# Will this change to a Trainium2 kernel pass its check?

The kernel runs 3 model parts in a row (vith, minicpm2, bitnet) on the 8 cores of one Trainium2 chip. It is written with Tile and Bass and kept as a source tree under src/, which a build step joins into one file. The check builds it, runs it in the instruction-level simulator with the race detector on, and compares the outputs with a reference. The source before the change passes.

## The change

~~~diff
--- a/src/schedule.py
+++ b/src/schedule.py
@@ -27,12 +27,12 @@
 def _vith(k, stream):
     k.stage = "v_qkv"
     weave(k, "v_qkv0", v_qkv.run(k, V0), (stream.beside(6), 0, 1))
-    weave(k, "v_qkv1", v_qkv.run(k, V1), (stream.beside(6), 0, 1))
+    weave(k, "v_qkv1", v_qkv.run(k, V1), (stream.beside(5), 0, 1))
     weave(k, "m_tables", m_tables.turn(k))
     weave(k, "b_tables", b_tables.build(k))
     k.stage = "v_attn"
     mixed = {}
-    weave(k, "v_attn", v_attention.run(k, mixed), (stream.beside(8, 2), 0, 1), (warm(k, banks.SUM, 10, 1), 0, 1), (by(3, v_oproj.run(k, V0, mixed=mixed)), 7, 1))
+    weave(k, "v_attn", v_attention.run(k, mixed), (stream.beside(10), 0, 1), (warm(k, banks.SUM, 10, 1), 0, 1), (by(3, v_oproj.run(k, V0, mixed=mixed)), 7, 1))
     v_oproj.share(k, V0)
     weave(k, "v_oproj1", v_oproj.run(k, V1, banks=banks.HIGH))
     v_oproj.share(k, V1)
@@ -42,11 +42,11 @@
     weave(k, "v_norm1", b_cache.turns(k, keys), (v_norms.second(k, V1), 2, 1), (m_mlp.clear(k), 7, 1))
     v_norms.share(k, V1)
     k.stage = "v_mlp"
-    weave(k, "v_up0", v_mlp.up(k, V0), (stream.beside(6), 0, 1))
-    weave(k, "v_down0", v_mlp.down(k, V0), (stream.beside(5), 0, 1))
+    weave(k, "v_up0", v_mlp.up(k, V0), (stream.beside(3), 0, 1))
+    weave(k, "v_down0", v_mlp.down(k, V0))
     v_oproj.share(k, V0)
     weave(k, "v_up1", v_mlp.up(k, V1, banks=banks.HIGH[:2]))
-    weave(k, "v_down1", v_mlp.down(k, V1, every=5), (_v0_to_m(k), 1, 1), (stream.beside(4), 0, 1))
+    weave(k, "v_down1", v_mlp.down(k, V1, every=5), (_v0_to_m(k), 1, 1), (stream.beside(3), 0, 1))
     m_norms.share(k, A)
     m_norms.share(k, B)
     v_oproj.share(k, V1)
@@ -70,12 +70,12 @@
     m_norms.share(k, A)
     weave(k, "v_rows1", v_output.turn(k, V1, banks.TURNS))
     v_output.store(k, V1)
-    weave(k, "m_gatea", m_mlp.gate_up(k, A, every=12, lag=1), (m_attention.run(k, B, (2,)), 0, 1), (stream.beside(5), 0, 1))
+    weave(k, "m_gatea", m_mlp.gate_up(k, A, every=12, lag=1), (m_attention.run(k, B, (2,)), 0, 1), (stream.beside(6, 2), 0, 1))
     weave(k, "m_downa", m_mlp.down(k, A))
     m_oproj.share(k, A)
     weave(k, "m_oprojb", m_oproj.run(k, B, banks=banks.HIGH))
     m_oproj.share(k, B)
-    weave(k, "m_qkvc", m_qkv.run(k, C))
+    weave(k, "m_qkvc", m_qkv.run(k, C), (stream.beside(5, 2), 0, 1))
     k.stage = "m_c"
     weave(k, "b_first", _a_to_bitnet(k), (warm(k, 0, 2, 2), 0, 1))
     b_norms.share(k)
@@ -85,10 +85,10 @@
     yield from b_norms.first(k, k.dve.count)
 def _bitnet(k, stream):
     k.stage = "b_attn"
-    weave(k, "b_qkv", b_qkv.run(k), (stream.beside(5, 3, "dve"), 0, 1), (b_norms.keep_input(k), 0, 1))
+    weave(k, "b_qkv", b_qkv.run(k), (b_norms.keep_input(k), 0, 1))
     b_qkv.share(k)
     b_norms.slices(k)
-    weave(k, "m_attnc1", m_attention.run(k, C, (1,)), (warm(k, 0, 4, 2), 0, 1))
+    weave(k, "m_attnc1", m_attention.run(k, C, (1,)), (stream.beside(6, 2), 0, 1), (warm(k, 0, 4, 2), 0, 1))
     m_output.store(k, A)
     weave(k, "b_rope", b_rope.run(k), (warm(k, 3, 2, 2), 0, 1))
     weave(k, "m_norm2b", m_norms.second(k, B), (warm(k, 0, 2, 2), 0, 1))
~~~

## Review

The diff changes the arguments of stream.beside in several weave lines of src/schedule.py, drops it from v_down0 and b_qkv, and adds it to m_qkvc and m_attnc1. Where is beside defined, and which lines of src/ call or hold the stream object?

~~~text
$ grep -rnE 'stream|beside' src
src/main.py:6:from src.common.stream import Stream
src/minicpm2/plan.py:3:from src.common.stream import Load
src/schedule.py:9:def _start(k, stream):
src/schedule.py:14:    stream.now(3)
src/schedule.py:27:def _vith(k, stream):
src/schedule.py:29:    weave(k, "v_qkv0", v_qkv.run(k, V0), (stream.beside(6), 0, 1))
src/schedule.py:30:    weave(k, "v_qkv1", v_qkv.run(k, V1), (stream.beside(6), 0, 1))
src/schedule.py:35:    weave(k, "v_attn", v_attention.run(k, mixed), (stream.beside(8, 2), 0, 1), (warm(k, banks.SUM, 10, 1), 0, 1), (by(3, v_oproj.run(k, V0, mixed=mixed)), 7, 1))
src/schedule.py:45:    weave(k, "v_up0", v_mlp.up(k, V0), (stream.beside(6), 0, 1))
src/schedule.py:46:    weave(k, "v_down0", v_mlp.down(k, V0), (stream.beside(5), 0, 1))
src/schedule.py:49:    weave(k, "v_down1", v_mlp.down(k, V1, every=5), (_v0_to_m(k), 1, 1), (stream.beside(4), 0, 1))
src/schedule.py:60:def _minicpm2(k, stream):
src/schedule.py:63:    weave(k, "m_attna", m_attention.run(k, A), (m_qkv.run(k, B), 0, 1), (stream.beside(8, 2), 0, 1), (v_output.turn(k, V0, (2, 2)), 0, 1))
src/schedule.py:73:    weave(k, "m_gatea", m_mlp.gate_up(k, A, every=12, lag=1), (m_attention.run(k, B, (2,)), 0, 1), (stream.beside(5), 0, 1))
src/schedule.py:86:def _bitnet(k, stream):
src/schedule.py:88:    weave(k, "b_qkv", b_qkv.run(k), (stream.beside(5, 3, "dve"), 0, 1), (b_norms.keep_input(k), 0, 1))
src/schedule.py:100:    weave(k, "m_attnc2", m_attention.run(k, C, (2,)), (m_mlp.gate_up(k, B, 0, 2, every=12), 0, 1), (stream.beside(10, 4), 3, 1))
src/schedule.py:114:    weave(k, "b_gate", b_mlp.gate(k), (stream.beside(8, 4, "dve"), 0, 1))
src/schedule.py:132:def run(k, stream):
src/schedule.py:134:    _start(k, stream)
src/schedule.py:135:    _vith(k, stream)
src/schedule.py:136:    _minicpm2(k, stream)
src/schedule.py:137:    _bitnet(k, stream)
src/common/stream.py:39:    def beside(self, count, each=1, behind="pe"):
src/vith/plan.py:3:from src.common.stream import Load
src/bitnet/plan.py:3:from src.common.stream import Load
~~~

The grep places beside at src/common/stream.py line 39, with Load imported by three plan.py files, and lists the weave lines that pass it. How does beside pick the next load, what does each load wait for, and what do count, each and behind mean?

~~~text
$ cat -n src/common/stream.py | sed -n '1,60p'
1	from src.common.section import section
2	RING = 6
3	class Load:
4	    def __init__(self, name, src, stage, view=lambda t: t[:], cut=1):
5	        self.name, self.src, self.stage, self.view, self.cut = name, src, stage, view, cut
6	    def pieces(self):
7	        return [(self, i) for i in range(self.cut)]
8	    def operands(self, k, i):
9	        dst, src = self.view(k.sb[self.name]), self.src(k)
10	        if self.cut == 1:
11	            return dst, src
12	        n = dst.shape[1]
13	        lo, hi = i * n // self.cut, (i + 1) * n // self.cut
14	        return dst[:, lo:hi], src[:, lo:hi]
15	class Stream:
16	    def __init__(self, k, loads, stages):
17	        self.k, self.stages = k, stages
18	        self.queue = [piece for load in loads for piece in load.pieces()]
19	        self.issued, self.counts = 0, {}
20	        self.ring = [k.tc.alloc_semaphore(f"load{i}") for i in range(RING)]
21	    def _issue(self):
22	        k, (load, i) = self.k, self.queue.pop(0)
23	        assert self.stages.index(load.stage) <= self.stages.index(k.stage), f"{load.name} is not due in {k.stage}"
24	        if self.counts.get("section") is not k.done:
25	            self.counts = {"section": k.done}
26	        slot = self.issued % RING
27	        sem, before = self.ring[slot], self.counts.get(slot, 0)
28	        if before:
29	            k.nc.sync.wait_ge(sem, before)
30	        dst, src = load.operands(k, i)
31	        k.nc.sync.dma_start(dst, src).then_inc(sem, 16)
32	        self.counts[slot] = before + 16
33	        k.done.setdefault((sem, before + 16), []).append(k.sb[load.name][:])
34	        self.issued += 1
35	    def now(self, count):
36	        for _ in range(count):
37	            with section(self.k, f"load_{self.issued}"):
38	                self._issue()
39	    def beside(self, count, each=1, behind="pe"):
40	        k = self.k
41	        line = getattr(k, behind)
42	        while not line.count:
43	            yield
44	        while count > 0:
45	            k.nc.sync.wait_ge(line.sem, line.count)
46	            for _ in range(min(each, count)):
47	                self._issue()
48	            count -= each
49	            yield
~~~

The grep showed beside only in src/schedule.py outside its definition. In which order do the phases of src/schedule.py follow each other from line 60 to line 137, and which later lines take loads?

~~~text
$ cat -n src/schedule.py | sed -n '60,138p'
60	def _minicpm2(k, stream):
61	    k.stage = "m_ab"
62	    weave(k, "m_qkva", warm(k, 3, 1, 8), (m_qkv.run(k, A), 0, 1), (m_norms.keep_input(k, A), 0, 1))
63	    weave(k, "m_attna", m_attention.run(k, A), (m_qkv.run(k, B), 0, 1), (stream.beside(8, 2), 0, 1), (v_output.turn(k, V0, (2, 2)), 0, 1))
64	    v_output.store(k, V0)
65	    weave(k, "m_oproja", m_oproj.run(k, A))
66	    m_oproj.share(k, A)
67	    weave(k, "m_firstc", _v1_to_m(k), (m_norms.keep_input(k, B), 3, 1))
68	    m_norms.share(k, C)
69	    weave(k, "m_attnb01", m_attention.run(k, B, (0, 1)), (m_norms.second(k, A), 3, 1), (m_norms.keep_input(k, C), 1, 1), (warm(k, 0, 6, 2), 0, 1))
70	    m_norms.share(k, A)
71	    weave(k, "v_rows1", v_output.turn(k, V1, banks.TURNS))
72	    v_output.store(k, V1)
73	    weave(k, "m_gatea", m_mlp.gate_up(k, A, every=12, lag=1), (m_attention.run(k, B, (2,)), 0, 1), (stream.beside(5), 0, 1))
74	    weave(k, "m_downa", m_mlp.down(k, A))
75	    m_oproj.share(k, A)
76	    weave(k, "m_oprojb", m_oproj.run(k, B, banks=banks.HIGH))
77	    m_oproj.share(k, B)
78	    weave(k, "m_qkvc", m_qkv.run(k, C))
79	    k.stage = "m_c"
80	    weave(k, "b_first", _a_to_bitnet(k), (warm(k, 0, 2, 2), 0, 1))
81	    b_norms.share(k)
82	    weave(k, "m_attnc0", m_attention.run(k, C, (0,)), (m_output.turn(k, A, (1, 2)), 0, 1), (warm(k, 0, 4, 2), 0, 1))
83	def _a_to_bitnet(k):
84	    yield from m_output.finish(k, A)
85	    yield from b_norms.first(k, k.dve.count)
86	def _bitnet(k, stream):
87	    k.stage = "b_attn"
88	    weave(k, "b_qkv", b_qkv.run(k), (stream.beside(5, 3, "dve"), 0, 1), (b_norms.keep_input(k), 0, 1))
89	    b_qkv.share(k)
90	    b_norms.slices(k)
91	    weave(k, "m_attnc1", m_attention.run(k, C, (1,)), (warm(k, 0, 4, 2), 0, 1))
92	    m_output.store(k, A)
93	    weave(k, "b_rope", b_rope.run(k), (warm(k, 3, 2, 2), 0, 1))
94	    weave(k, "m_norm2b", m_norms.second(k, B), (warm(k, 0, 2, 2), 0, 1))
95	    m_norms.share(k, B)
96	    weave(k, "b_scores", b_scores.run(k, banks.B_KEYS, banks.B_ROWS, banks.B_BACK), (warm(k, 0, 2, 2), 0, 1))
97	    weave(k, "b_mix", b_mix.run(k))
98	    b_mix.share(k)
99	    k.stage = "b_oproj"
100	    weave(k, "m_attnc2", m_attention.run(k, C, (2,)), (m_mlp.gate_up(k, B, 0, 2, every=12), 0, 1), (stream.beside(10, 4), 3, 1))
101	    weave(k, "m_oprojc", m_oproj.run(k, C, banks=banks.WIDE))
102	    m_oproj.share(k, C)
103	    weave(k, "b_oproj", b_oproj.run(k))
104	    b_oproj.share(k)
105	    weave(k, "m_gateb1", m_mlp.gate_up(k, B, 2, 4, every=12))
106	    weave(k, "m_downb", m_mlp.down(k, B, banks=banks.WIDE))
107	    m_oproj.share(k, B)
108	    k.stage = "b_mlp"
109	    weave(k, "b_norm2", b_norms.second(k), (warm(k, 0, 2, 2), 0, 1))
110	    b_norms.share(k)
111	    weave(k, "m_norm2c", m_norms.second(k, C), (warm(k, 0, 2, 2), 0, 1))
112	    m_norms.share(k, C)
113	    weave(k, "warm_b_gate", warm(k, 3, 1, 8))
114	    weave(k, "b_gate", b_mlp.gate(k), (stream.beside(8, 4, "dve"), 0, 1))
115	    weave(k, "m_finb", m_output.finish(k, B))
116	    weave(k, "b_up", b_mlp.up(k), (m_output.turn(k, B, (2, 7)), 1, 1))
117	    b_mlp.share(k)
118	    m_output.store(k, B)
119	    v_output.to_dram(k)
120	    m_output.to_dram(k, A, B)
121	    k.stage = "tail"
122	    weave(k, "m_gatec", m_mlp.gate_up(k, C, every=12))
123	    for first in (True, False):
124	        weave(k, f"m_downc{first}", m_mlp.down(k, C, banks=(0, 1, 3), half=first))
125	        m_mlp.share_half(k, C, first)
126	    weave(k, "b_down", b_down.run(k))
127	    b_down.store(k)
128	    for first in (True, False):
129	        weave(k, f"m_finc{first}", m_output.finish(k, C, half=first))
130	        weave(k, f"m_rowsc{first}", m_output.turn(k, C, banks.TURNS, half=first))
131	        m_output.store_last(k, C, half=first)
132	def run(k, stream):
133	    k.stage = "start"
134	    _start(k, stream)
135	    _vith(k, stream)
136	    _minicpm2(k, stream)
137	    _bitnet(k, stream)
~~~

The reads showed that stream.py issues pieces in strict queue order, asserts the stage of each piece and waits for one engine count; schedule.py lines 60 to 137 gave the later phases. Which Load entries fill the queue, in which order, with which stages and cuts, and where is Stream built?

~~~text
$ grep -rnE 'Load\(|Stream\(|loads|LOADS|STAGES|cut=|def weave' src
src/main.py:8:from src.schedule import STAGES, run
src/main.py:15:    arena = Arena(nc, consts.ENTRIES + vectors.ENTRIES + norm.ENTRIES + vith.ENTRIES + minicpm2.ENTRIES + bitnet.ENTRIES, STAGES)
src/main.py:20:        run(k, Stream(k, vith.LOADS + bitnet.KEYS + minicpm2.LOADS + bitnet.LOADS, STAGES))
src/minicpm2/plan.py:63:LOADS = [
src/minicpm2/plan.py:64:    Load("m_wqkv", _tiles("minicpm2_w_q", cols=slice(0, 128)), "v_qkv", _part(0, 128)),
src/minicpm2/plan.py:65:    Load("m_wqkv", _tiles("minicpm2_w_k"), "v_qkv", _part(128, 192)),
src/minicpm2/plan.py:66:    Load("m_wqkv", _tiles("minicpm2_w_q", cols=slice(128, 192)), "v_qkv", _part(192, 256)),
src/minicpm2/plan.py:67:    Load("m_wqkv", _tiles("minicpm2_w_v"), "v_qkv", _part(256, 320)),
src/minicpm2/plan.py:68:    Load("m_wo01", lambda k: k.ins["minicpm2_w_o"][0:128, :], "v_attn"),
src/minicpm2/plan.py:69:    Load("m_wo2", lambda k: k.ins["minicpm2_w_o"][128:192, :], "v_attn", lambda t: t[0:64, :]),
src/minicpm2/plan.py:70:    Load("m_wgate", _tiles("minicpm2_w_gate"), "v_attn", cut=4),
src/minicpm2/plan.py:71:    Load("m_wup", _tiles("minicpm2_w_up"), "v_attn", cut=4),
src/minicpm2/plan.py:72:    Load("m_wdown", lambda k: k.ins["minicpm2_w_down"][0:384, :].rearrange("(t p) m -> p t m", p=128), "v_attn", lambda t: t[:, 0:3, :], cut=3),
src/minicpm2/plan.py:73:    Load("m_wdown", lambda k: k.ins["minicpm2_w_down"][384:480, :], "v_attn", lambda t: t[32:128, 3, :]),
src/schedule.py:8:STAGES = ["start", "v_qkv", "v_attn", "v_mlp", "m_ab", "m_c", "b_attn", "b_oproj", "b_mlp", "tail", "end"]
src/common/section.py:33:def weave(k, name, main, *others):
src/common/stream.py:4:    def __init__(self, name, src, stage, view=lambda t: t[:], cut=1):
src/common/stream.py:16:    def __init__(self, k, loads, stages):
src/common/stream.py:18:        self.queue = [piece for load in loads for piece in load.pieces()]
src/vith/plan.py:47:LOADS = [
src/vith/plan.py:48:    Load("v_wv", _perm("vith_w_v"), "start"),
src/vith/plan.py:49:    Load("v_wq", _perm("vith_w_q"), "start"),
src/vith/plan.py:50:    Load("v_wk", _perm("vith_w_k"), "start"),
src/vith/plan.py:51:    Load("v_wo", _rows("vith_w_o", DIM), "start"),
src/vith/plan.py:52:    Load("v_wup", _rows("vith_w_up"), "start", cut=5),
src/vith/plan.py:53:    Load("v_wdown", _rows("vith_w_down"), "start", cut=5),
src/bitnet/plan.py:56:KEYS = [Load("b_kraw", _pairs("bitnet_k_past"), "v_qkv", cut=6)]
src/bitnet/plan.py:57:LOADS = [
src/bitnet/plan.py:58:    Load("b_wqkv", _tiles("bitnet_w_q"), "m_ab", _part(0, Q_COLS), cut=5),
src/bitnet/plan.py:59:    Load("b_wqkv", _tiles("bitnet_w_k"), "m_ab", _part(Q_COLS, KV_END)),
src/bitnet/plan.py:60:    Load("b_wqkv", _tiles("bitnet_w_v"), "m_ab", _part(KV_END, QKV)),
src/bitnet/plan.py:61:    Load("b_v", _pairs("bitnet_v_past"), "m_ab", cut=6),
src/bitnet/plan.py:62:    Load("b_wo", _tiles("bitnet_w_o"), "b_attn", cut=5),
src/bitnet/plan.py:63:    Load("b_wgate", _tiles("bitnet_w_gate"), "b_oproj", cut=5),
src/bitnet/plan.py:64:    Load("b_wup", _tiles("bitnet_w_up"), "b_oproj", cut=5),
src/bitnet/plan.py:65:    Load("b_wdown", _tiles("bitnet_w_down", HID), "b_mlp", cut=8),
~~~

The grep gave the list: plan.py files of vith, bitnet and minicpm2 cut 14, 6, 18 and 36 pieces, joined at src/main.py line 20, 74 in total, while the new counts add to 73; two hazards are the last b_wdown piece and b_wo written behind pe. How does weave run its generators?

~~~text
$ cat -n src/common/section.py | sed -n '1,80p'
1	from contextlib import contextmanager
2	SETS = 3
3	class Line:
4	    def __init__(self, tc, name):
5	        self.sem, self.count = tc.alloc_semaphore(name), 0
6	    def mark(self, inst):
7	        inst.then_inc(self.sem, 1)
8	        self.count += 1
9	        return self.count
10	def wait(engine, line, count):
11	    if count:
12	        engine.wait_ge(line.sem, count)
13	class Lines:
14	    def __init__(self, tc):
15	        self.sets = [{n: Line(tc, f"{n}{i}") for n in ("pe", "act", "dve", "pool")} for i in range(SETS)]
16	        self.turn = 0
17	    def next(self):
18	        self.turn += 1
19	        lines = self.sets[self.turn % SETS]
20	        for line in lines.values():
21	            line.count = 0
22	        return lines
23	@contextmanager
24	def section(k, name):
25	    lines = k.lines.next()
26	    k.pe, k.act, k.dve, k.pool = (lines[n] for n in ("pe", "act", "dve", "pool"))
27	    k.done = {}
28	    with k.tc.tile_critical(name=name, done=k.done):
29	        yield
30	        for line in lines.values():
31	            if line.count:
32	                k.done.setdefault((line.sem, line.count), [])
33	def weave(k, name, main, *others):
34	    with section(k, name):
35	        for i, _ in enumerate(main):
36	            for stage, first, every in others:
37	                if i >= first and (i - first) % every == 0:
38	                    next(stage, None)
39	        for stage, _, _ in others:
40	            for _ in stage:
41	                pass
~~~

The grep placed the Stream construction at src/main.py line 20. What stands after run there: does any line test that the queue is empty, load what remains, or fill SBUF before the kernel starts?

~~~text
$ cat -n src/main.py | sed -n '1,50p'
1	from src.bitnet import plan as bitnet
2	from src.common import consts, exchange, norm, vectors
3	from src.common.arena import Arena
4	from src.common.hw import BF16
5	from src.common.kernel import Kernel
6	from src.common.stream import Stream
7	from src.minicpm2 import plan as minicpm2
8	from src.schedule import STAGES, run
9	from src.vith import plan as vith
10	RECEIVERS = ("v_hall", "v_rs", "m_hall", "m_rs", "b_hall", "b_mine", "b_xs", "b_hidall", "b_outall", "m_rowsall")
11	def input_shard_spec():
12	    return {**vith.SHARDS, **minicpm2.SHARDS, **bitnet.SHARDS}
13	def tile_stack_vith_minicpm2_bitnet_kernel(tc, ins, outs):
14	    nc = tc.nc
15	    arena = Arena(nc, consts.ENTRIES + vectors.ENTRIES + norm.ENTRIES + vith.ENTRIES + minicpm2.ENTRIES + bitnet.ENTRIES, STAGES)
16	    k = Kernel(tc, ins, outs, arena)
17	    k.dram = {"v_out": nc.dram_tensor("v_out", [512, 1280], BF16, addr_space="Shared"), "m_out": nc.dram_tensor("m_out", [512, 1536], BF16, addr_space="Shared")}
18	    receivers = [name for name in arena.sb if name.startswith(RECEIVERS)]
19	    with tc.manual_schedule(), exchange.opened(k, [*receivers, *k.dram.values()]):
20	        run(k, Stream(k, vith.LOADS + bitnet.KEYS + minicpm2.LOADS + bitnet.LOADS, STAGES))
~~~

The grep showed the KEYS list in src/bitnet/plan.py line 56, second in the queue, and the LOADS list in lines 57 to 65, the queue's last part. Where does this file place b_wo, b_wdown, b_v and b_wqkv, during which stages, and what shapes do they have?

~~~text
$ cat -n src/bitnet/plan.py | sed -n '1,70p'
1	from src.bitnet.config import COLS, DIM, HALF, HEADS, HID, HIDDEN, HID_TILES, KV, KV_COLS, MINE, OUT_COLS, PAIRS, PAST, Q_COLS, QKV, SEQS, TILES, WIDTH
2	from src.common.hw import BF16, CORES, F32, MESH
3	from src.common.stream import Load
4	SHARDS = {
5	    **{f"bitnet_w_{n}": (None, MESH) for n in ("q", "k", "v", "o", "gate", "up", "down")},
6	    "bitnet_k_past": (MESH, None, None, None),
7	    "bitnet_v_past": (MESH, None, None, None),
8	}
9	ENTRIES = [
10	    ("b_kraw", (128, PAIRS, DIM), BF16, "v_qkv", "v_mlp"),
11	    ("b_kt", (128, PAIRS, PAST), BF16, "v_attn", "b_attn"),
12	    ("b_v", (128, PAIRS, DIM), BF16, "m_ab", "b_attn"),
13	    ("b_wqkv", (128, TILES, QKV), BF16, "m_ab", "b_attn"),
14	    ("b_wo", (128, TILES, OUT_COLS), BF16, "b_attn", "b_oproj"),
15	    ("b_wgate", (128, TILES, HIDDEN), BF16, "b_oproj", "tail"),
16	    ("b_wup", (128, TILES, HIDDEN), BF16, "b_oproj", "tail"),
17	    ("b_wdown", (HID, CORES * HID_TILES, OUT_COLS), BF16, "b_mlp", "end"),
18	    ("b_trig", (128, 2), BF16, "start", "v_qkv"),
19	    ("b_sgn", (128, 2), F32, "start", "v_qkv"),
20	    ("b_rot", (128, 128), BF16, "start", "b_attn"),
21	    ("b_x", (128, TILES, MINE), F32, "m_c", "tail"),
22	    ("b_h", (128, TILES, MINE), BF16, "m_c", "tail"),
23	    ("b_hall", (128, CORES, TILES * MINE), BF16, "m_ab", "tail"),
24	    ("b_ht", (128, TILES, SEQS), BF16, "b_attn", "tail"),
25	    ("b_xtok", (MINE, WIDTH), BF16, "m_c", "b_attn"),
26	    ("b_xs", (SEQS, OUT_COLS), BF16, "m_ab", "tail"),
27	    ("b_x1s", (SEQS, OUT_COLS), F32, "b_oproj", "end"),
28	    ("b_qkv", (SEQS, QKV), BF16, "b_attn", "b_attn"),
29	    ("b_mine", (MINE, CORES * QKV), BF16, "m_c", "b_mlp"),
30	    ("b_t", (128, QKV * CORES // DIM, MINE), BF16, "b_attn", "b_attn"),
31	    ("b_q", (128, HEADS, MINE), BF16, "b_attn", "b_attn"),
32	    ("b_k", (128, KV, MINE), F32, "b_attn", "b_attn"),
33	    ("b_prod", (128, COLS), F32, "b_attn", "b_attn"),
34	    ("b_st", (128, COLS), F32, "b_attn", "b_attn"),
35	    ("b_p", (HALF, 2, PAST + 2), BF16, "b_attn", "b_attn"),
36	    ("b_stat", (HALF, 8), F32, "b_attn", "b_attn"),
37	    ("b_pt", (128, COLS), BF16, "b_attn", "b_attn"),
38	    ("b_pn", (1, COLS), BF16, "b_attn", "b_attn"),
39	    ("b_mnew", (128, COLS), F32, "b_attn", "b_attn"),
40	    ("b_mix", (128, HEADS, MINE), BF16, "b_attn", "b_oproj"),
41	    ("b_y", (SEQS, OUT_COLS), BF16, "b_oproj", "b_oproj"),
42	    ("b_relu", (SEQS, HIDDEN), F32, "b_mlp", "tail"),
43	    ("b_hid", (SEQS, HIDDEN), BF16, "b_mlp", "tail"),
44	    ("b_hidt", (HID, HID_TILES * SEQS), BF16, "b_mlp", "end"),
45	    ("b_hidall", (HID, CORES, HID_TILES * SEQS), BF16, "b_mlp", "end"),
46	    ("b_out", (SEQS, OUT_COLS), BF16, "b_mlp", "end"),
47	    ("b_outall", (SEQS, CORES, OUT_COLS), BF16, "b_mlp", "end"),
48	]
49	def _tiles(name, p=128):
50	    return lambda k: k.ins[name][:, :].rearrange("(t p) m -> p t m", p=p)
51	def _part(lo, hi):
52	    return lambda t: t[:, :, lo:hi]
53	def _pairs(name):
54	    return lambda k: k.ins[name][:, :, :, :].rearrange("b h s e -> s (b h) e")
55	KV_END = Q_COLS + KV_COLS
56	KEYS = [Load("b_kraw", _pairs("bitnet_k_past"), "v_qkv", cut=6)]
57	LOADS = [
58	    Load("b_wqkv", _tiles("bitnet_w_q"), "m_ab", _part(0, Q_COLS), cut=5),
59	    Load("b_wqkv", _tiles("bitnet_w_k"), "m_ab", _part(Q_COLS, KV_END)),
60	    Load("b_wqkv", _tiles("bitnet_w_v"), "m_ab", _part(KV_END, QKV)),
61	    Load("b_v", _pairs("bitnet_v_past"), "m_ab", cut=6),
62	    Load("b_wo", _tiles("bitnet_w_o"), "b_attn", cut=5),
63	    Load("b_wgate", _tiles("bitnet_w_gate"), "b_oproj", cut=5),
64	    Load("b_wup", _tiles("bitnet_w_up"), "b_oproj", cut=5),
65	    Load("b_wdown", _tiles("bitnet_w_down", HID), "b_mlp", cut=8),
66	]
~~~

section.py drains every side generator, src/main.py ends at run with no queue test, and b_wdown is (HID, CORES * HID_TILES, OUT_COLS), live from b_mlp to end, cut in 8 on axis 1. Which lines of src/ touch b_wdown, b_wo or b_v, so that a missing or moved piece would be read?

~~~text
$ grep -rnE 'b_wdown|b_wo\b|"b_v"|"b_wqkv"|HID_TILES =|HID_TILES,|^HID' src
src/minicpm2/config.py:7:HIDDEN = 480
src/minicpm2/config.py:8:HID_STARTS = (0, 128, 256, 352)
src/minicpm2/config.py:9:HID_TILES = 4
src/minicpm2/mlp.py:6:from src.minicpm2.config import HID_STARTS, HID_TILES, TILES
src/minicpm2/mlp.py:7:def gate_up(k, part, lo=0, hi=HID_TILES, every=None, lag=0):
src/minicpm2/mlp.py:49:        HID_TILES, banks, ["m_wdown", f"m_hid{n}"], every,
src/minicpm2/plan.py:4:from src.minicpm2.config import DIM, HEADS, HIDDEN, HID_TILES, PART_TILES, TILES, WIDTH
src/minicpm2/plan.py:16:    ("m_wdown", (128, HID_TILES, WIDTH), BF16, "v_attn", "tail"),
src/minicpm2/plan.py:56:        (f"m_hid{_n}", (128, HID_TILES, _p.count), BF16, *_mlp),
src/vith/config.py:7:HIDDEN = 640
src/vith/config.py:8:HID_TILES = HIDDEN // 128
src/vith/mlp.py:7:from src.vith.config import HID_TILES, TILES
src/vith/mlp.py:8:def up(k, part, lo=0, hi=HID_TILES, banks=PRODUCTS, lag=0):
src/vith/mlp.py:27:        HID_TILES, PRODUCTS, ["v_wdown", f"v_hid{n}"], every,
src/vith/plan.py:4:from src.vith.config import DIM, HEADS, HIDDEN, HID_TILES, MINE, TILES, WIDTH
src/vith/plan.py:17:    ("v_wdown", (128, HID_TILES, WIDTH), BF16, "start", "v_mlp"),
src/vith/plan.py:40:        (f"v_hid{_n}", (128, HID_TILES, _p.count), BF16, "v_mlp", "v_mlp"),
src/bitnet/down.py:1:from src.bitnet.config import HID_TILES, OUT_COLS, SEQS
src/bitnet/down.py:12:        mm = nc.tensor.matmul(ps, lhsT=hid[:, t, :], rhs=sb["b_wdown"][:, t, :], start=t == 0, stop=t == steps - 1)
src/bitnet/down.py:15:    k.finish(pe=[B_DOWN, "b_hidall", "b_wdown"], dve=[B_DOWN, "b_x1s", "b_out"])
src/bitnet/mix.py:18:        mm = pe.matmul(out[:, c : c + 4], lhsT=sb["b_v"][:, pair, :], rhs=sb["b_pt"][:, c : c + 4], start=True, stop=True)
src/bitnet/mix.py:21:    k.finish(pe=[*B_MIX, "b_v", "b_pt", "b_pn", "ones"], dve=[*B_MIX, "b_mnew", "b_t", "b_mix"])
src/bitnet/config.py:19:HID = 108
src/bitnet/config.py:20:HID_TILES = 4
src/bitnet/config.py:21:HIDDEN = HID * HID_TILES
src/bitnet/mlp.py:2:from src.bitnet.config import HID, HIDDEN, HID_TILES, SEQS
src/bitnet/plan.py:1:from src.bitnet.config import COLS, DIM, HALF, HEADS, HID, HIDDEN, HID_TILES, KV, KV_COLS, MINE, OUT_COLS, PAIRS, PAST, Q_COLS, QKV, SEQS, TILES, WIDTH
src/bitnet/plan.py:12:    ("b_v", (128, PAIRS, DIM), BF16, "m_ab", "b_attn"),
src/bitnet/plan.py:13:    ("b_wqkv", (128, TILES, QKV), BF16, "m_ab", "b_attn"),
src/bitnet/plan.py:14:    ("b_wo", (128, TILES, OUT_COLS), BF16, "b_attn", "b_oproj"),
src/bitnet/plan.py:17:    ("b_wdown", (HID, CORES * HID_TILES, OUT_COLS), BF16, "b_mlp", "end"),
src/bitnet/plan.py:58:    Load("b_wqkv", _tiles("bitnet_w_q"), "m_ab", _part(0, Q_COLS), cut=5),
src/bitnet/plan.py:59:    Load("b_wqkv", _tiles("bitnet_w_k"), "m_ab", _part(Q_COLS, KV_END)),
src/bitnet/plan.py:60:    Load("b_wqkv", _tiles("bitnet_w_v"), "m_ab", _part(KV_END, QKV)),
src/bitnet/plan.py:61:    Load("b_v", _pairs("bitnet_v_past"), "m_ab", cut=6),
src/bitnet/plan.py:62:    Load("b_wo", _tiles("bitnet_w_o"), "b_attn", cut=5),
src/bitnet/plan.py:65:    Load("b_wdown", _tiles("bitnet_w_down", HID), "b_mlp", cut=8),
src/bitnet/qkv.py:11:    v = yield from product.run(k, ps, sb["b_ht"], sb["b_wqkv"], ready)
src/bitnet/qkv.py:16:    k.finish(pe=[B_QKV, "b_ht", "b_wqkv"], dve=[B_QKV, "b_ht", "b_hall", "b_qkv"], act=[B_QKV, "b_ht", "b_hall", "b_qkv"])
src/bitnet/oproj.py:12:    v = yield from product.run(k, ps, sb["b_ht"], sb["b_wo"], ready)
(41 lines in all)
~~~

src/main.py line 15 builds Arena from the entries with their first and last stages. How does the arena place a tensor, which tensors may share its bytes, and is any memory initialised between two owners?

~~~text
$ cat -n src/common/arena.py | sed -n '1,60p'
1	from concourse import mybir
2	from src.common.hw import BF16, F32
3	ALIGN = 64
4	SPARE = 1024
5	def bytes_of(shape, dtype):
6	    n = mybir.dt.size(dtype)
7	    for d in shape[1:]:
8	        n *= d
9	    return -(-n // ALIGN) * ALIGN
10	def lay(entries, stages, base, limit):
11	    spans = {}
12	    for order, (name, shape, dtype, first, last) in enumerate(entries):
13	        a, b = stages.index(first), stages.index(last)
14	        assert a <= b and name not in spans, name
15	        spans[name] = (bytes_of(shape, dtype), a, b, order)
16	    queue = sorted(spans, key=lambda n: (-(spans[n][2] - spans[n][1]) * spans[n][0], spans[n][3]))
17	    for _ in range(50):
18	        placed, out = [], {}
19	        for name in queue:
20	            size, a, b, _ = spans[name]
21	            at = base
22	            for lo, hi in sorted((lo, hi) for lo, hi, c, d in placed if not (d < a or b < c)):
23	                if lo - at >= size:
24	                    break
25	                at = max(at, hi)
26	            if at + size > limit:
27	                break
28	            placed.append((at, at + size, a, b))
29	            out[name] = at
30	        else:
31	            return out, max(hi for _, hi, _, _ in placed)
32	        queue.remove(name)
33	        queue.insert(max(0, len(out) // 2), name)
34	    raise AssertionError(f"{name}: no room for {size} bytes")
35	class Arena:
36	    def __init__(self, nc, entries, stages):
37	        base = -(-nc.sbuf_base // ALIGN) * ALIGN
38	        at, top = lay(entries, stages, base, nc.sbuf_usable_end - SPARE)
39	        print(f"SBUF plan: {top - base} bytes from {base} of {nc.sbuf_usable_end}")
40	        self.slab = nc.alloc_sbuf_tensor("arena", [128, (top - nc.sbuf_base) // 2], BF16)
41	        self.sb = {e[0]: nc.alloc_sbuf_tensor_at(e[0], list(e[1]), e[2], offset=at[e[0]]) for e in entries}
42	        self.name_of = {t.name: n for n, t in self.sb.items()}
43	        self.banks = [nc.alloc_psum_tensor(f"bank{i}", [128, 512], F32) for i in range(8)]
44	    def __getitem__(self, name):
45	        return self.sb[name]
~~~

arena.py lays tensors by stage spans into one slab and initialises nothing, so b_wdown shares bytes with tensors that ended before b_mlp; the grep shows src/bitnet/down.py line 12 reading b_wdown[:, t, :]. How far does t run there, so that tiles 28 to 31 of the last piece are or are not read?

~~~text
$ cat -n src/bitnet/down.py | sed -n '1,30p'
1	from src.bitnet.config import HID_TILES, OUT_COLS, SEQS
2	from src.common import exchange
3	from src.common.banks import B_DOWN
4	from src.common.hw import ALU, CORES
5	from src.common.section import wait
6	def run(k):
7	    nc, sb = k.nc, k.sb
8	    hid = sb["b_hidall"][:].rearrange("p r (m n) -> p (r m) n", n=SEQS)
9	    steps = CORES * HID_TILES
10	    ps = k.bank(B_DOWN, SEQS, OUT_COLS)
11	    for t in range(steps):
12	        mm = nc.tensor.matmul(ps, lhsT=hid[:, t, :], rhs=sb["b_wdown"][:, t, :], start=t == 0, stop=t == steps - 1)
13	    wait(nc.vector, k.pe, k.pe.mark(mm))
14	    k.dve.mark(nc.vector.tensor_tensor(sb["b_out"][:], ps, sb["b_x1s"][:], op=ALU.add))
15	    k.finish(pe=[B_DOWN, "b_hidall", "b_wdown"], dve=[B_DOWN, "b_x1s", "b_out"])
16	    yield
17	def store(k):
18	    sb = k.sb
19	    exchange.gather(k, sb["b_outall"][:], sb["b_out"][:])
20	    k.nc.sync.dma_start(k.outs[2][:, :].rearrange("n (r f) -> n r f", r=CORES), sb["b_outall"][:])
~~~

Beside the count of pieces, b_wo, b_v and b_wqkv are now written in other sections, b_wo behind pe where b_qkv had dve. Where does the library define tile_critical, and does it or the simulator look at reads of bytes that another tensor wrote last?

~~~text
$ grep -rnE 'def tile_critical|uninit|unwritten|stale|never written|last writer|not written' lib/concourse
(library or docs, not printed)
~~~

down.py lines 9 to 12 read b_wdown tiles 0 to 31, the last piece included. The grep pointed to tile_rust.pyi line 849 for tile_critical and to an uninitialized-read option in timeline_sim.py line 176. What does tile_critical promise about the order of blocks and of done, for the moved loads?

~~~text
$ cat -n lib/concourse/tile_rust.pyi | sed -n '846,915p'
(library or docs, not printed)
~~~

The stub lists tile_critical's arguments and a data-dependency method but no promise about order between blocks, so the order for the moved loads stays open. The missing piece is settled: 74 pieces queued, 73 issued, the last being b_wdown tiles 28 to 31, read by down.py. Does the check report a read of those unloaded bytes?

## Verdict

1. The change redistributes stream.beside counts. stream.py line 22 pops pieces in order; beside issues exactly count.
2. Queue: vith 4+5+5=14, b_kraw 6, minicpm2 4+2+4+4+3+1=18, bitnet 5+1+1+6+5+5+5+8=36: 74 pieces.
3. Before: 3+6+6+8+6+5+4+8+5+5+10+8=74.
4. Now: 3+6+5+10+3+3+8+6+5+6+10+8=73. The b_gate line issues pieces 65 to 72; piece 73, the last of b_wdown, is never issued.
5. plan.py line 17 gives b_wdown CORES * HID_TILES = 32 tiles; cut=8 makes piece 73 tiles 28 to 31. down.py lines 9 to 12 read all 32. main.py ends at run without testing the queue; arena.py writes nothing. Those bytes are unwritten or hold a tensor that ended before b_mlp. This hazard should fire.
6. Stage assertion: the new positions respect it: pieces 51 to 54 (b_wo) go out in b_attn, piece 65 (b_wup) in b_mlp. b_wqkv (38 to 44) is complete in m_qkvc before b_qkv, b_v (45 to 50) in m_attnc1 before b_mix, b_wo in m_attnc2 before b_oproj.
7. Open: overwrites of earlier tensors by moved loads, such as b_wo behind pe instead of dve; the stub shows no ordering rule. They are likely ordered by Tile's tracking, and weigh less than step 5. Wrong values is the nearest other outcome if stale bytes go unreported.

Forecast: bad read.

## The check

~~~text
tile_stack_vith_minicpm2_bitnet.py: 50 modules, 1744 lines
E   concourse.bass_interp.WorkerFailure: Worker process crashed during simulation: 1 (exit code 1), 2 (exit code 1), 4 (exit code 1), 5 (exit code 1), 6 (exit code 1), 7 (exit code 1), 8 (exit code 1)
E   Worker 1 raised RuntimeError: Attempt to read data for sbuf tensor timed_kernel/b_wdown_222 (id: 135) accessed memory that's potentially conflicting with
E     - timed_kernel/b_wqkv_218 (debug: Some(OpDebugInfo(OpDebugInfoData { op_name: None, tensorizer_id: None, filename: Some("tile_stack_vith_minicpm2_bitnet.py"), lineno: Some(56), bass_funcname: Some("common_arena__Arena.__init__"), kernel_name: Some("test_tile_stack_vith_minicpm2_bitnet:timed_kernel"), 
E    [len(self.mem_ids) = 165]
E   caused by RuntimeError: in instruction I-3859: OpDebugInfo(OpDebugInfoData { op_name: None, tensorizer_id: None, filename: Some("tile_stack_vith_minicpm2_bitnet.py"), lineno: Some(332), bass_funcname: Some("bitnet_down__run"), kernel_name: Some("test_tile_stack_vith_minicpm2_bitnet:timed_kernel"), 
E   (The other workers' errors are in this exception's `raised`, and on stderr.)
1 failed
~~~

## Finding the cause

The check answered yes: worker 1 raised on a read of b_wdown in bitnet_down__run, with bytes of b_wqkv there. That fits the missing piece, tiles 28 to 31. Can the one lost load be restored at src/schedule.py line 91, so that m_attnc2 and b_gate again issue the same pieces as before the change, without a race in m_attnc1?

The message names a read of b_wdown in bitnet_down__run that meets bytes of b_wqkv. The queue of src/common/stream.py holds 74 pieces (14 vith, 6 b_kraw, 18 minicpm2, 36 bitnet). The change in src/schedule.py issues 3+6+5+10+3+3+8+6+5+6+10+8=73, where the old counts gave 74. From m_attnc1 on, the stream lags by one: m_attnc1 ends after piece 54, m_attnc2 after 64, b_gate after 72. Piece 73, tiles 28 to 31 of b_wdown, stays in the queue and nothing tests for it. down.py lines 11 and 12 read all 32 tiles, so they read bytes that b_wqkv, live from m_ab to b_attn, left in the shared slab. The rebalanced counts, with six at line 91, set it off.

~~~diff
--- a/src/schedule.py
+++ b/src/schedule.py
@@ -88,7 +88,7 @@
     weave(k, "b_qkv", b_qkv.run(k), (b_norms.keep_input(k), 0, 1))
     b_qkv.share(k)
     b_norms.slices(k)
-    weave(k, "m_attnc1", m_attention.run(k, C, (1,)), (stream.beside(6, 2), 0, 1), (warm(k, 0, 4, 2), 0, 1))
+    weave(k, "m_attnc1", m_attention.run(k, C, (1,)), (stream.beside(7, 2), 0, 1), (warm(k, 0, 4, 2), 0, 1))
     m_output.store(k, A)
     weave(k, "b_rope", b_rope.run(k), (warm(k, 3, 2, 2), 0, 1))
     weave(k, "m_norm2b", m_norms.second(k, B), (warm(k, 0, 2, 2), 0, 1))
~~~

The check likely passes: m_attnc1 issues pieces 49 to 55, which completes b_wo, m_attnc2 issues 56 to 65 and b_gate 66 to 73, so b_wdown is whole before b_down. The remaining risk is an overwrite by b_wo in m_attnc1.

~~~text
tile_stack_vith_minicpm2_bitnet.py: 50 modules, 1744 lines
Relative error of output 0 in the simulator: 3.357e-03
Relative error of output 1 in the simulator: 3.805e-03
Relative error of output 2 in the simulator: 6.495e-03
1 passed
~~~

## Why

The queue in src/common/stream.py holds 74 pieces, taken strictly in order. The change to src/schedule.py makes the counts of `now` and `beside` add to 73, so the last piece, `b_wdown` tiles 28 to 31, is never issued, and src/main.py ends at `run` without testing the queue. src/bitnet/down.py lines 11 and 12 read all 32 tiles; the changed kernel failed on a `b_wdown` read in that function, on memory potentially conflicting with `b_wqkv`. Raising line 91 from six pieces to seven, with nothing else altered, passed. The runs do not show whether the added piece could stand in another section, nor what orders the moved `b_wo` writes.

Here the kernel failed with counts adding to 73 of 74 pieces, and passed with 74, both before the change and in the repaired version.

Read before the verdict: src/common/stream.py:1-60, src/schedule.py:60-138, src/common/section.py:1-80, src/main.py:1-50, src/bitnet/plan.py:1-70, src/common/arena.py:1-60, src/bitnet/down.py:1-30, lib/concourse/tile_rust.pyi:846-915.
